# Will this change to a Trainium2 kernel pass its check?

The kernel runs 3 model parts in a row (gemma, jetmoe, whisper) on the 8 cores of one Trainium2 chip. It is written with Tile and Bass and kept as a source tree under src/, which a build step joins into one file. The check builds it, runs it in the instruction-level simulator with the race detector on, and compares the outputs with a reference. The source before the change passes.

## The change

~~~diff
--- a/src/whisper/body.py
+++ b/src/whisper/body.py
@@ -74,13 +74,12 @@
     k.vn = k.tile("w_out", "vn", [128, NF, 320])
     k.late = late_weights(k)
     order = """
-        row_tables late_constants K11 T20 T21 load_middle:0 M0 own K20 residual1 norms K30 load_middle:1
-        T40 K31 fold_cq
+        row_tables late_constants K11 T20 T21 M0 own K20 residual1 load_middle:0 norms K30 K31 load_middle:1 T40 fold_cq
     """
     play_units(k, order)
     k.bg.loads += k.late
     order = """
-        T41 M2 spread_cq K40 swap_k:0:4 T50 T51 K41 cross_q K50- K51- M4- v_bias- swap_cq q_tiles settle swap_k:4:6
+        T41 M2 spread_cq K40 swap_k:0:4 T50 T51 cross_q K41 K50- swap_cq K51- M4- v_bias- q_tiles settle swap_k:4:6
     """
     play_units(k, order)
     k.kv_banks[:] = KV_BANKS[1]
~~~

## Review

The diff reorders units in two order strings of src/whisper/body.py: load_middle:0 moves behind residual1, load_middle:1 behind K31, and swap_cq moves ahead of K51, M4 and v_bias. What surrounds these strings in body.py, and which names does it bind for play_units, load_middle and swap_cq?

~~~text
$ cat -n src/whisper/body.py | sed -n '40,110p'
40	    q_tiles=cross_q_tiles, qc_tile=cross_qc_tile, swap_v=swap_v, cross_scores=cross_scores,
41	    cross_softmax=cross_softmax, norm=cross_norm, turn_cross=cross_transpose, spread_norm=cross_spread,
42	)
43	def first_stages(k):
44	    first_vectors(k)
45	    small_loads(k)
46	def connect(k):
47	    received = k.received_tiles()
48	    k.ex = open_exchange(k, received, SENDS, 1, "b", patient=False)
49	    k.seen = [t for t in received if t is not k.OUT]
50	def self_attention(k, finish):
51	    k.nc.scalar.preload_act_table_set("natural_log_exp_and_others")
52	    k.lnA, out = feature_columns(k, "tokens", k.rowsA, "lnA", "lnA", F32, NK)
53	    ln1_normalize(k)
54	    out()
55	    keep_warm(k, 5, 4)
56	    ln1_transpose(k)
57	    finish()
58	    keep_warm(k, 2, 4)
59	    constants(k)
60	    qkv_bias(k)
61	    out = residual_columns(k)
62	    project_qkv(k, 0)
63	    project_qkv(k, 1)
64	    out()
65	    more_constants(k)
66	    evacuate_qk(k)
67	    order = """
68	        swap_c project:2 turn T00 T01 scores:0 scores:1 take_v k_bias K00a K01a warm:2:0 softmax:0 softmax:1
69	        turn_p:0:1 warm:1:0 mix:0:1 gather_O K00b turn_c load_next T10 scores:2 T11 softmax:2 K01b K10 turn_p:2
70	        warm:1:4 mix:2 gather_C
71	    """
72	    play_units(k, order)
73	def keys(k):
74	    k.vn = k.tile("w_out", "vn", [128, NF, 320])
75	    k.late = late_weights(k)
76	    order = """
77	        row_tables late_constants K11 T20 T21 load_middle:0 M0 own K20 residual1 norms K30 load_middle:1
78	        T40 K31 fold_cq
79	    """
80	    play_units(k, order)
81	    k.bg.loads += k.late
82	    order = """
83	        T41 M2 spread_cq K40 swap_k:0:4 T50 T51 K41 cross_q K50- K51- M4- v_bias- swap_cq q_tiles settle swap_k:4:6
84	    """
85	    play_units(k, order)
86	    k.kv_banks[:] = KV_BANKS[1]
87	    second_residual(k)
88	def values(k):
89	    k.bg.rate = 2
90	    order = """
91	        V00 V01 V10 V11 settle swap_v:0:2 cross_scores:0 qc_tile cross_softmax:0
92	        V20 V21 settle swap_v:2:3 cross_scores:1 cross_softmax:1
93	    """
94	    play_units(k, order)
95	    k.nc.scalar.preload_act_table_set("gelu_apprx_tanh_and_others")
96	    order = """
97	        V30 V31 settle swap_v:3:4 V40- V41- settle swap_v:4:5 norm:0 V50- V51- settle swap_v:5:6
98	        turn_cross:0:0 turn_cross:1:0 turn_cross:0:1 turn_cross:1:1 warm:1:6
99	    """
100	    play_units(k, order)
101	    cross_mix(k, [(g, f) for g in range(2) for f in range(4)] + [(0, 4), (1, 4)])
102	    play_units(k, "norm:1 spread_norm warm:1:6")
103	    cross_mix(k, [(0, 5), (1, 5)], last=True)
104	    cross_out(k)
105	    gather_cmix(k)
106	def mlp_and_output(k, collect, stores):
107	    keep_warm(k, 6, 6)
108	    fold_up(k, (0, 1, 2))
109	    co_projection(k, lambda: keep_warm(k, 2, 3))
110	    fold_up(k, (3, 4))
~~~

body.py lines 76-84 show the old orders and lines 40-42 end a table from unit names to functions; the lines did not show load_middle's or swap_cq's binding. The trailing dash in K50- also needs its meaning. Where over src/ are the functions of these unit names, play_units, settle, swap, load_middle and kv_banks defined and used?

~~~text
$ grep -rnE 'load_middle|swap_cq|def play_units|settle|swap_k|kv_banks|KV_BANKS|cross_qc_tile|cross_q\b|fold_cq|def cross_q|residual1|spread_cq' src
src/jetmoe/body.py:139:    k.ex.settle()
src/whisper/body.py:12:from src.whisper.cross_kv import kv_units, swap_k, swap_v
src/whisper/body.py:13:from src.whisper.cross_q import cross_q, cross_q_tiles, cross_qc_tile, fold_cq, spread_cq, swap_cq
src/whisper/body.py:16:from src.whisper.plan import KV_BANKS
src/whisper/body.py:23:def play_units(k, order):
src/whisper/body.py:30:def load_middle(k, n):
src/whisper/body.py:32:def settle_units(k):
src/whisper/body.py:33:    k.bg.settle()
src/whisper/body.py:38:    gather_C=gather_mixC, residual1=first_residual, residual2=second_residual, load_middle=load_middle,
src/whisper/body.py:39:    settle=settle_units, fold_cq=fold_cq, spread_cq=spread_cq, cross_q=cross_q, swap_cq=swap_cq, swap_k=swap_k,
src/whisper/body.py:40:    q_tiles=cross_q_tiles, qc_tile=cross_qc_tile, swap_v=swap_v, cross_scores=cross_scores,
src/whisper/body.py:77:        row_tables late_constants K11 T20 T21 load_middle:0 M0 own K20 residual1 norms K30 load_middle:1
src/whisper/body.py:78:        T40 K31 fold_cq
src/whisper/body.py:83:        T41 M2 spread_cq K40 swap_k:0:4 T50 T51 K41 cross_q K50- K51- M4- v_bias- swap_cq q_tiles settle swap_k:4:6
src/whisper/body.py:86:    k.kv_banks[:] = KV_BANKS[1]
src/whisper/body.py:91:        V00 V01 V10 V11 settle swap_v:0:2 cross_scores:0 qc_tile cross_softmax:0
src/whisper/body.py:92:        V20 V21 settle swap_v:2:3 cross_scores:1 cross_softmax:1
src/whisper/body.py:97:        V30 V31 settle swap_v:3:4 V40- V41- settle swap_v:4:5 norm:0 V50- V51- settle swap_v:5:6
src/whisper/body.py:118:    k.ex.settle()
src/whisper/cross_q.py:7:def fold_cq(k):
src/whisper/cross_q.py:19:def spread_cq(k):
src/whisper/cross_q.py:25:def cross_q(k):
src/whisper/cross_q.py:33:def swap_cq(k):
src/whisper/cross_q.py:39:def cross_q_tiles(k):
src/whisper/cross_q.py:45:def cross_qc_tile(k):
src/whisper/cross_kv.py:6:from src.whisper.plan import KV_BANKS
src/whisper/cross_kv.py:65:    k.kv_banks = list(KV_BANKS[0])
src/whisper/cross_kv.py:67:        k.kv_banks.append(k.kv_banks.pop(0))
src/whisper/cross_kv.py:68:        return k.kv_banks[-1]
src/whisper/cross_kv.py:82:def swap_k(k, lo, hi):
src/whisper/plan.py:27:KV_BANKS = ([2, 3, 4], [6, 7])
src/schedule.py:34:        gemma.ex_out.settle()
src/gemma/body.py:76:    k.ex.settle()
src/common/order.py:26:        self.settle()
src/common/order.py:31:    def settle(self):
src/common/exchange.py:25:                self._settle_oldest()
src/common/exchange.py:95:    def _settle_oldest(self):
src/common/exchange.py:103:            self._settle_oldest()
src/common/exchange.py:104:    def settle(self):
src/common/exchange.py:106:            self._settle_oldest()
~~~

The grep gave the bindings: play_units at body.py:23, load_middle at body.py:30, swap_cq at cross_q.py:33, settle into k.bg at body.py:33, kv_banks rotating at cross_kv.py:65-68. The moved swap_cq and cross_q, and the folded buffers, sit in cross_q.py. What does each unit allocate, write and read there, and in which banks and tags?

~~~text
$ cat -n src/whisper/cross_q.py | sed -n '1,75p'
1	import concourse.bass as bass
2	from src.common.hw import ACT, DVE, F32
3	from src.common.products import accumulate, product, scaled_sum, take, turned
4	from src.common.vectors import split_high_low
5	from src.whisper.columns import token_stats
6	from src.whisper.config import CW, NA, NB, NK, T, TC
7	def fold_cq(k):
8	    nc = k.nc
9	    rows = k.psum("cq_rows", [2, CW])
10	    pairs = [(k.lnB[:, a, 0:2], k.w_cq[:, a, :]) for a in range(NK)] + [(k.second[:], k.b_cq[:])]
11	    accumulate(nc, rows[:], pairs)
12	    full = k.tile("tokens", "cqrows", [2, CW], F32)
13	    take(nc, DVE, full[:], rows[:])
14	    k.cq_rows = k.tile("tokens", "cqrows_hilo", [2, 2, CW])
15	    split_high_low(nc, [k.cq_rows[:, n, :] for n in range(2)], full[:])
16	    k.row_of = k.tile("tokens", "row_of", [2, 2, T])
17	    for n in range(2):
18	        take(nc, DVE, k.row_of[:, n, :], k.c.ident[0:2, n : n + 1].broadcast_to([2, T]))
19	def spread_cq(k):
20	    ps = k.psum("cq_spread", [T, 2, CW])
21	    for n in range(2):
22	        accumulate(k.nc, ps[:, n, :], [(k.row_of[:, n, :], k.cq_rows[:, part, :]) for part in range(2)])
23	    k.cq_gb = k.tile("tokens", "cq_gb", [T, 2, CW], F32)
24	    take(k.nc, ACT, k.cq_gb[:], ps[:])
25	def cross_q(k):
26	    ps = k.psum("cq", [T, CW])
27	    accumulate(k.nc, ps[:], [(k.X1[:, a, :], k.w_cq[:, a, :]) for a in range(NK)])
28	    minus_mean, rstd = token_stats(k, k.ST1, "ln2")
29	    tmp = k.tile("tokens", "cq_tmp", [T, CW], F32)
30	    scaled_sum(k.nc, tmp[:], k.cq_gb[:, 0, :], minus_mean, ps[:])
31	    k.cq = k.tile("tokens", "cq", [T, CW])
32	    scaled_sum(k.nc, k.cq[:], tmp[:], rstd, k.cq_gb[:, 1, :])
33	def swap_cq(k):
34	    def moves(parity):
35	        at = (128, 0)[parity]
36	        half = slice(32 * parity, 32 * parity + 32)
37	        return [(flip, [(k.cqc[:, half], k.cq[:, at : at + 32])]) for flip in (1, 0)]
38	    k.ex.pair(moves)
39	def cross_q_tiles(k):
40	    pt = turned(k, "cqT", [k.cq[:, bass.ds(k.o_at, 128)]])[:, 0, :]
41	    for tile, n, tokens in ((k.QA, NA, slice(0, NA)), (k.QB, NB, slice(NA, T))):
42	        for h in range(2):
43	            p = slice(64 * h, 64 * h + 64)
44	            take(k.nc, DVE, tile[p, n * h : n * h + n], pt[p, tokens])
45	def cross_qc_tile(k):
46	    ptc = k.psum("cqcT", [64, TC])
47	    product(k.nc, ptc[:], k.cqc[:], k.c.ident[:T, bass.ds(k.t_at, TC)])
48	    take(k.nc, DVE, k.QC[0:64, 2 * NB : 120], ptc[:])
~~~

The grep placed kv_units, the bank rotation (lines 65-68) and swap_k (line 82) in src/whisper/cross_kv.py, and kv_units there builds the K, T and M units whose places the diff touches. Which tiles, tags, banks and loads does each unit take, and how do T, M and K units depend on one another?

~~~text
$ cat -n src/whisper/cross_kv.py | sed -n '1,80p'
1	from src.common.hw import ACT, ALU, BF16, DVE, F32, P, ts
2	from src.common.order import Background
3	from src.common.products import accumulate, combine, take, take_shifted, transpose_all
4	from src.common.vectors import feature_blocks
5	from src.whisper.config import HF, NF, NK
6	from src.whisper.plan import KV_BANKS
7	from src.whisper.vectors import vector_units
8	def frames(f):
9	    return slice(P * f, P * f + P)
10	def transposes(k, f, half):
11	    def unit():
12	        ps = k.psum("memT", [P, 5, P], BF16, half)
13	        mem = feature_blocks(k.mem[f][:], NK)[:, ts(half, 5), :]
14	        last = transpose_all(k.nc, k.c.ident[:], [(ps[:, a, :], mem[:, a, :]) for a in range(5)])
15	        dst = k.memT[:, 5 * half : 5 * half + 5, frames(f)]
16	        return last, lambda: take(k.nc, (DVE, ACT)[half], dst, ps[:])
17	    return unit
18	def k_heads(k, f, n, bank):
19	    cell = {}
20	    dst, bias = k.kn[:, HF * n + P * f : HF * n + P * f + P], k.b_ckf[:, n : n + 1]
21	    cols = slice(192 * n, 192 * n + 128)
22	    def multiply(half):
23	        pairs = [(k.w_ck[half][:, a, cols], k.memT[:, 5 * half + a, frames(f)]) for a in range(5)]
24	        return accumulate(k.nc, cell["ps"][:], pairs, start=half == 0, stop=half == 1)
25	    def first():
26	        cell["ps"] = k.psum(bank(), [P, P])
27	        return multiply(0), None
28	    def second():
29	        last, ps = multiply(1), cell["ps"]
30	        return last, lambda: take_shifted(k.nc, (DVE, ACT)[n], dst, ps[:], bias)
31	    def whole():
32	        first()
33	        return second()
34	    return first, second, whole
35	def k_middle(k, f, bank):
36	    def unit():
37	        ps = k.psum(bank(), [P, P])
38	        for a in range(NK):
39	            for b in range(2):
40	                k.nc.tensor.matmul(
41	                    ps[64 * b : 64 * b + 64, :], lhsT=k.w_ck[a // 5][:, a % 5, 128:192],
42	                    rhs=k.memT[:, a, frames(f + b)], start=a == 0, stop=a == NK - 1,
43	                )
44	        def out():
45	            for b in range(2):
46	                rows = slice(64 * b, 64 * b + 64)
47	                take_shifted(k.nc, ACT, k.kco[0:64, frames(f + b)], ps[rows, :], k.b_ckf[rows, 2:3])
48	        return None, out
49	    return unit
50	def v_frames(k, f, bank):
51	    cell = {}
52	    def multiply(half):
53	        pairs = [(k.memT[:, a, frames(f)], k.w_cv[a // 5][:, a % 5, :]) for a in range(5 * half, 5 * half + 5)]
54	        return accumulate(k.nc, cell["ps"][:], pairs, start=half == 0, stop=half == 1)
55	    def first():
56	        cell["ps"] = k.psum(bank(), [P, 320])
57	        return multiply(0), None
58	    def second():
59	        last, ps = multiply(1), cell["ps"]
60	        return last, lambda: combine(k.nc, k.vn[:, f, :], ps[:], k.b_cvb[:], ALU.add)
61	    return first, second
62	def kv_units(k):
63	    k.kco = k.tile("vectors", "kco", [P, HF])
64	    k.b_ckf = k.tile("vectors", "b_ckf", [P, 3], F32)
65	    k.kv_banks = list(KV_BANKS[0])
66	    def bank():
67	        k.kv_banks.append(k.kv_banks.pop(0))
68	        return k.kv_banks[-1]
69	    units = dict(zip(("k_bias", "norms", "own", "v_bias"), vector_units(k, bank)))
70	    for f in range(NF):
71	        v = v_frames(k, f, bank)
72	        for n in range(2):
73	            units[f"T{f}{n}"] = transposes(k, f, n)
74	            for part, unit in zip(("a", "b", ""), k_heads(k, f, n, bank)):
75	                units[f"K{f}{n}{part}"] = unit
76	            units[f"V{f}{n}"] = v[n]
77	        if f % 2 == 0:
78	            units[f"M{f}"] = k_middle(k, f, bank)
79	    return Background(k.stream, units, reads)
80	def reads(name):
~~~

The grep placed play_units at body.py:23 and load_middle at body.py:30, the interpreter of the changed strings and a unit that moved. What does a trailing dash mean in a unit name, and what does load_middle issue?

~~~text
$ cat -n src/whisper/body.py | sed -n '1,42p'
1	from src.common.exchange import open_exchange
2	from src.common.hw import F32
3	from src.common.order import play
4	from src.common.products import keep_warm
5	from src.common.vectors import feature_columns
6	from src.whisper.columns import residual, residual_columns
7	from src.whisper.config import NF, NK
8	from src.whisper.cross_attn import (
9	    co_projection, cross_mix, cross_norm, cross_out, cross_scores, cross_softmax, cross_spread, cross_transpose,
10	    gather_cmix,
11	)
12	from src.whisper.cross_kv import kv_units, swap_k, swap_v
13	from src.whisper.cross_q import cross_q, cross_q_tiles, cross_qc_tile, fold_cq, spread_cq, swap_cq
14	from src.whisper.loads import first_loads, first_vectors, late_weights, next_loads, small_loads
15	from src.whisper.mlp import exchange_partials, final_residual, fold_up, gather_output, mlp, reduce_columns
16	from src.whisper.plan import KV_BANKS
17	from src.whisper.self_attn import (
18	    evacuate_qk, evacuate_v, gather_mixC, gather_mixO, ln1_normalize, ln1_transpose, o_projection, project_qkv,
19	    self_mix, self_mix_transpose, self_scores, self_softmax, self_transposes, self_transposes_c, swap_c,
20	)
21	from src.whisper.vectors import constants, late_constants, mask, more_constants, qkv_bias, row_tables
22	SENDS = 20
23	def play_units(k, order):
24	    play(k, order, STAGES, background=k.bg)
25	def first_residual(k):
26	    k.res1 = residual(k, k.xb, 4, 0, "x1")
27	    o_projection(k, lambda: play_units(k, "K21 T30"), lambda: play_units(k, "T31"))
28	def second_residual(k):
29	    k.res2 = residual(k, k.x1f, 5, 2, "x2", more=6)
30	def load_middle(k, n):
31	    k.stream.behind(k.middle_loads[n], k.bg.last)
32	def settle_units(k):
33	    k.bg.settle()
34	STAGES = dict(
35	    warm=keep_warm, more_constants=more_constants, row_tables=row_tables, late_constants=late_constants,
36	    load_next=next_loads, swap_c=swap_c, project=project_qkv, take_v=evacuate_v, turn=self_transposes, turn_c=self_transposes_c,
37	    scores=self_scores, softmax=self_softmax, turn_p=self_mix_transpose, mix=self_mix, gather_O=gather_mixO,
38	    gather_C=gather_mixC, residual1=first_residual, residual2=second_residual, load_middle=load_middle,
39	    settle=settle_units, fold_cq=fold_cq, spread_cq=spread_cq, cross_q=cross_q, swap_cq=swap_cq, swap_k=swap_k,
40	    q_tiles=cross_q_tiles, qc_tile=cross_qc_tile, swap_v=swap_v, cross_scores=cross_scores,
41	    cross_softmax=cross_softmax, norm=cross_norm, turn_cross=cross_transpose, spread_norm=cross_spread,
42	)
~~~

Body.py line 31 showed that load_middle hangs middle_loads[n] behind k.bg.last, and cross_kv.py line 79 makes k.bg a Background from src/common/order.py; line 23 of body.py did not show the dash. Possible hazards: the load's anchor may change to a unit that does not follow the last reader of the old bytes, PSUM banks of evacuations held in the queue, and a pair exchange inserted before v_bias. How do play and Background treat the dash, last, reads and settle?

~~~text
$ cat -n src/common/order.py | sed -n '1,80p'
1	def run(steps, count=None):
2	    while count is None or count > 0:
3	        try:
4	            next(steps)
5	        except StopIteration:
6	            return
7	        if count is not None:
8	            count -= 1
9	def play(k, order, stages, steps=(), background=None):
10	    for word in order.split():
11	        name, *args = word.rstrip("*-").split(":")
12	        if name in steps:
13	            run(steps[name], None if word.endswith("*") else 1)
14	        elif background is not None and name in background.units:
15	            background.unit(name, load=not word.endswith("-"))
16	        else:
17	            stages[name](k, *(int(arg) if arg.isdigit() else arg for arg in args))
18	class Background:
19	    def __init__(self, stream, units, reads):
20	        self.stream, self.units, self.reads = stream, units, reads
21	        self.evacuate, self.pending, self.last = None, None, None
22	        self.loads, self.rate = [], 1
23	    def unit(self, name, load=True):
24	        assert self.pending not in self.reads(name), (self.pending, name)
25	        last, evacuate = self.units.pop(name)()
26	        self.settle()
27	        self.evacuate, self.pending, self.last = evacuate, name, last or self.last
28	        if self.loads and load:
29	            self.stream.behind(self.loads[: self.rate], self.last)
30	            del self.loads[: self.rate]
31	    def settle(self):
32	        if self.evacuate:
33	            self.evacuate()
34	        self.evacuate, self.pending = None, None
~~~

Order.py lines 23-33 showed that a unit's evacuation is emitted after the next unit's matmuls or at a settle, and the dash (line 15) skips a background load. Hence fold_cq now runs with T40 pending instead of K31, cross_q with T51 pending instead of K41, and swap_cq with K50 pending. Which PSUM banks do plan.py's tags cq_rows, cq, memT and the rotating KV_BANKS take?

~~~text
$ cat -n src/whisper/plan.py | sed -n '1,75p'
1	from src.common.arena import SLOT, area
2	REGIONS = dict(
3	    frames=area("D3"),
4	    memT=area("H0"),
5	    w_cv=area("D2", SLOT, 6400),
6	    frames_last=area("D0", 4768, SLOT),
7	    w_v=area("D2", 0, 3840),
8	    more=area("D2", 3840, 4352),
9	    vectors=area("F", 0, 11264),
10	    w_cq=area("H2", 19520, 3200),
11	    w_out=area("H1"),
12	    w_down=area("C", 0, 12800),
13	    probs=area("D1"),
14	    far=area("F G", 13920, 10656),
15	    near=area("A B", 0, 5120),
16	    tokens=area("H2", 0, 19520),
17	    x1=area("C", 12800, 5184),
18	    x2=area("D0", 4768 + SLOT, 5472),
19	)
20	BANKS = dict(
21	    lnA=5, hT=7, hT_act=5, b_qkv=2, x_columns=3, qk=6, v=7, qkT=5, qkcT=7, scores=(6, 5, 7), pT=6, mix=5,
22	    x_new=(5, 6), gram=7,
23	    memT=(0, 1), cq_rows=0, cq_spread=5, cq=7, cqT=7, cqcT=5,
24	    cross_scores=(0, 3), cross_pT=(0, 1, 3, 4), norm=0, cross_mix=(2, 5),
25	    up_rows=4, up=(0, 1, 2, 3, 4), down=(7, 5, 0), token_row=6, x_rows=7, reduced=4,
26	)
27	KV_BANKS = ([2, 3, 4], [6, 7])
~~~

Plan.py lines 21-23 put cq_rows in bank 0 and memT half 0 in bank 0, so T40 (half 0, cross_kv.py line 12) is pending in bank 0 when fold_cq claims it; cq is bank 7 against memT half 1 in bank 1. The weight now lies on what a claim on an occupied bank does. Where does src/ define psum, stream.behind and middle_loads, and which pools or tile releases serve them?

~~~text
$ grep -rnE 'def psum|BANKS|def behind|middle_loads|tile_pool|alloc_tile_pool|release\(|def place|psum_tensor|space=|\.ex\.pair|def pair|overlap' src
src/jetmoe/down.py:6:from src.jetmoe.plan import CUT_BANKS, DOWN_BANKS, TURN_BANKS
src/jetmoe/down.py:9:    return Sums(k.bank, DOWN_BANKS, CAP, STRIDE)
src/jetmoe/down.py:31:    if which not in CUT_BANKS[g]:
src/jetmoe/down.py:33:    b, sums = CUT_BANKS[g][which], down_sums(k)
src/jetmoe/down.py:34:    at, n = DOWN_BANKS[b]
src/jetmoe/down.py:43:    nc.tensor.wait_ge(p.cut[g], len(CUT_BANKS[g]))
src/jetmoe/down.py:44:    if g and TURN_BANKS[g] == TURN_BANKS[g - 1]:
src/jetmoe/down.py:46:    for u, b in enumerate(TURN_BANKS[g]):
src/jetmoe/down.py:56:    src, dst = k.bank[TURN_BANKS[g][u]][:].bitcast(BF16)[:, 0 : n * P], k.y_send[i][:, u, at : at + n * P]
src/jetmoe/body.py:2:from src.common.hw import ACT, AF, DVE, N_BANKS, N_CORES, P, POOL
src/jetmoe/body.py:83:        done(p.upped, N_BANKS, k.sg, k.hT)
src/jetmoe/layer.py:1:from src.common.hw import BF16, F32, N_BANKS, N_CORES, P
src/jetmoe/layer.py:9:from src.jetmoe.plan import BANKS, REGIONS
src/jetmoe/layer.py:12:        super().__init__(program, "jetmoe", out, REGIONS, BANKS)
src/jetmoe/layer.py:23:        self.bank = self.map.hold(range(N_BANKS), [P, 512])
src/jetmoe/shared.py:1:from src.common.hw import ACT, AF, ALU, BF16, N_BANKS, N_CORES, P, ts
src/jetmoe/shared.py:54:    return k.bank[N_BANKS - 1][:, 512 - DSL : 512]
src/jetmoe/plan.py:41:BANKS = dict(route=6, weigh=7)
src/jetmoe/plan.py:42:DOWN_BANKS = ((0, 3), (3, 3), (6, 2), (8, 2), (10, 3), (13, 3))
src/jetmoe/plan.py:43:CUT_BANKS = ({DVE: 0, ACT: 1}, {DVE: 2, ACT: 3}, {DVE: 4}, {ACT: 5})
src/jetmoe/plan.py:44:TURN_BANKS = ((6, 7), (0, 1), (2, 3), (4, 5))
src/jetmoe/plan.py:45:SUM_BANKS = ({DVE: 2, ACT: 3}, {DVE: 6, ACT: 7}, {ACT: 0}, {ACT: 1})
src/jetmoe/plan.py:46:LATE_BANKS = (0, 1)
src/jetmoe/routed.py:1:from src.common.hw import AF, ALU, N_BANKS, P, ts
src/jetmoe/routed.py:41:    freed_by_act = {(0, PER_BANK * b): lambda b=b: wait(p.gated, b + 1) for b in range(N_BANKS)}
src/jetmoe/routed.py:64:    in_turn(p.filled, [(k.nc.vector, multiply(b, *span), p.upped) for b, span in enumerate(sums.spans)], N_BANKS)
src/jetmoe/combine.py:6:from src.jetmoe.plan import SUM_BANKS
src/jetmoe/combine.py:10:    width, (_, at) = GROUPS[g][1] * P // len(SUM_BANKS[g]), in_batch(g)
src/jetmoe/combine.py:11:    for n, (which, b) in enumerate(SUM_BANKS[g].items()):
src/whisper/body.py:16:from src.whisper.plan import KV_BANKS
src/whisper/body.py:31:    k.stream.behind(k.middle_loads[n], k.bg.last)
src/whisper/body.py:86:    k.kv_banks[:] = KV_BANKS[1]
src/whisper/cross_q.py:38:    k.ex.pair(moves)
src/whisper/cross_kv.py:6:from src.whisper.plan import KV_BANKS
src/whisper/cross_kv.py:65:    k.kv_banks = list(KV_BANKS[0])
src/whisper/cross_kv.py:87:    k.ex.pair(moves)
src/whisper/cross_kv.py:95:    k.ex.pair(moves)
src/whisper/layer.py:5:from src.whisper.plan import BANKS, REGIONS
src/whisper/layer.py:8:        super().__init__(program, "whisper", out, REGIONS, BANKS)
src/whisper/plan.py:20:BANKS = dict(
(62 lines in all)
~~~

The truncated list showed whisper/layer.py line 8 passing REGIONS and BANKS up to a base class (and jetmoe/layer.py line 23 calling self.map.hold), but it did not show psum's definition or middle_loads' setting. In src/common, where are psum, the map, hold and stream.behind defined?

~~~text
$ grep -rnE 'def (psum|tile|hold|behind|pair|claim|take_bank|bank|place|put)\b|tile_pool|release|min_join|class .*:$|tile_from|open_psum' src/common
src/common/sync.py:4:class Semaphores:
src/common/sync.py:41:class Signals:
src/common/arena.py:31:class Arena:
src/common/arena.py:37:    def place(self, owner, lo, hi, name, shape, dtype):
src/common/arena.py:42:    def release(self, owner):
src/common/arena.py:44:    def bank(self, bank, shape, dtype, name):
src/common/arena.py:50:class Map:
src/common/arena.py:54:    def tile(self, region, name, shape, dtype=BF16):
src/common/arena.py:63:            self.arena.release((self.layer, region))
src/common/arena.py:67:    def hold(self, banks, shape, dtype=F32):
src/common/arena.py:74:    def bank(self, use, shape, dtype=F32, turn=0):
src/common/stream.py:5:class Load(NamedTuple):
src/common/stream.py:13:class Stream:
src/common/stream.py:31:    def behind(self, loads, after):
src/common/order.py:18:class Background:
src/common/constants.py:5:class Constants:
src/common/vectors.py:29:class TokenRow:
src/common/ring.py:4:class Piece(NamedTuple):
src/common/ring.py:7:class Ring:
src/common/ring.py:38:class Sums:
src/common/ring.py:56:class Reader:
src/common/exchange.py:12:class Exchange:
src/common/exchange.py:62:    def pair(self, moves, beside=()):
src/common/exchange.py:101:    def release(self, tile):
src/common/program.py:6:class Program:
src/common/program.py:16:class Layer:
src/common/program.py:23:    def tile(self, region, name, shape, dtype=BF16):
src/common/program.py:25:    def psum(self, use, shape, dtype=F32, turn=0):
src/common/topology.py:6:class Core:
~~~

The result located Arena.bank and Map.bank in src/common/arena.py at lines 44 and 74, Layer.psum in program.py line 25, Stream.behind in stream.py line 31, and Exchange.pair in exchange.py line 62. The claim of cq_rows on bank 0 against the pending T40 decides. What does Arena.bank do with a bank that another tensor still occupies, and is a release emitted?

~~~text
$ cat -n src/common/arena.py | sed -n '28,85p'
28	    assert at + size <= whole, (names, at, size)
29	    return sum(AREAS[name] for name in order[:first]) + at, size
30	assert sum(AREAS.values()) <= SBUF_BYTES
31	class Arena:
32	    def __init__(self, sbuf, psum):
33	        self.sbuf, self.psum = sbuf, psum
34	        self.live = []
35	        self.held = {}
36	        self.banks = 0
37	    def place(self, owner, lo, hi, name, shape, dtype):
38	        for a, b, other, tile in self.live:
39	            assert hi <= a or b <= lo, f"{owner} {name} [{lo}, {hi}) would land on {other} {tile} [{a}, {b})"
40	        self.live.append((lo, hi, owner, name))
41	        return self.sbuf.tile(list(shape), dtype, name=f"{owner[0]}_{name}", offset=lo)
42	    def release(self, owner):
43	        self.live = [one for one in self.live if one[2] != owner]
44	    def bank(self, bank, shape, dtype, name):
45	        n = -(-prod(shape[1:]) * BYTES[dtype] // BANK)
46	        taken = self.held.keys() & set(range(bank, bank + n))
47	        assert not taken, f"{name} on banks {taken}, which {self.held} hold"
48	        self.banks += 1
49	        return self.psum.tile(list(shape), dtype, name=f"{name}_{self.banks}", offset=bank * BANK)
50	class Map:
51	    def __init__(self, arena, layer, regions, banks=()):
52	        self.arena, self.layer, self.regions, self.banks = arena, layer, regions, dict(banks)
53	        self.used = dict.fromkeys(regions, 0)
54	    def tile(self, region, name, shape, dtype=BF16):
55	        (base, size), at = self.regions[region], self.used[region]
56	        n = (prod(shape[1:]) * BYTES[dtype] + GRAIN - 1) // GRAIN * GRAIN
57	        assert at + n <= size, f"{self.layer} {region} is full at {name}: {at} + {n} > {size}"
58	        self.used[region] = at + n
59	        return self.arena.place((self.layer, region), base + at, base + at + n, name, shape, dtype)
60	    def free(self, *regions):
61	        for region in regions:
62	            self.used[region] = 0
63	            self.arena.release((self.layer, region))
64	    def close(self):
65	        self.free(*self.regions)
66	        self.let_go()
67	    def hold(self, banks, shape, dtype=F32):
68	        tiles = [self.arena.bank(bank, shape, dtype, f"{self.layer}_held") for bank in banks]
69	        self.arena.held |= dict.fromkeys(banks, self.layer)
70	        return tiles
71	    def let_go(self, *banks):
72	        for bank in banks or [bank for bank, layer in self.arena.held.items() if layer == self.layer]:
73	            del self.arena.held[bank]
74	    def bank(self, use, shape, dtype=F32, turn=0):
75	        banks = self.banks[use] if isinstance(use, str) else use
76	        bank = banks if isinstance(banks, int) else banks[turn % len(banks)]
77	        return self.arena.bank(bank, shape, dtype, f"{self.layer}_{use if isinstance(use, str) else 'bank'}")
~~~

Arena.py lines 44-49 showed no release: a bank is claimed by psum.tile with an explicit offset, and only a held bank is refused. So the Tile library decides whether cq_rows waits for T40's tile in bank 0 or supersedes it. Where in lib/concourse does a pool tile taken at an offset meet older overlapping tiles?

~~~text
$ grep -rnE 'overlap|[Rr]eleased|stale|use.after|offset: .*None|offset is not None|[Dd]eadlock' lib/concourse/tile.py
(library or docs, not printed)
~~~

The grep in lib/concourse/tile.py pointed to lines 78-93 and 751-780, which mention a deadlock for slot state and for collectives; it did not show the rule for an offset tile over an older tile. Do the pages in docs/ state when such a new tile waits, and what a later read of the older tile, here T40's evacuation, comes to?

~~~text
$ grep -rnE 'offset=|same (bytes|slot|bank|memory)|[Dd]eadlock|[Rr]eleased?\b.*(tile|slot)|(tile|slot).*[Rr]eleased?\b|last (use|access|read)' docs
(library or docs, not printed)
~~~

In 02-tile.md, line 48 holds back the first write of a tile placed by offset until earlier-written tiles on those bytes are used for the last time, line 246 has the release of a tile depend on all that access it, and line 206, on manual_schedule regions, has the compile stop in a deadlock when an instruction needs a pool slot and nothing but a later instruction of its own engine frees it. T40 and cq_rows share bank 0. Manual order was not read, so a cycle is only likely. Does the check find this cycle?

## Verdict

1. The change puts T40 directly before fold_cq; in the old order K31 stood between them (body.py lines 77-78). It also moves load_middle, K41 and swap_cq.
2. Order.py lines 23-33 emit a unit's evacuation only after the next background unit's matmuls, or at settle. K31 formerly emitted T40's evacuation before fold_cq. fold_cq is a stage and settles nothing, so T40's evacuation now comes after fold_cq, when T41 is played.
3. T40 is memT half 0, in bank 0, and cq_rows is bank 0 (plan.py line 23; cross_kv.py line 12; arena.py lines 74-77). Arena.bank refuses only held banks, so the claim goes through.
4. The first cq_rows matmul waits for the release of T40's tile, which waits for its evacuation on DVE (cross_kv.py line 16). On DVE, fold_cq's take of cq_rows (cross_q.py line 13) is written ahead of that evacuation and waits for the matmul. This closes a cycle if the written order is kept, which is likely but was not read.
5. cross_q with T51 pending is closed for banks: cq is 7, memT half 1 is 1.
6. Open: the anchor and old bytes of load_middle (middle_loads and stream.behind unread), the exchange order of swap_cq (pair unread), and the reads assertion (reads unread). Each weighs less than the cycle in step 4.

Forecast: deadlock.

## The check

~~~text
tile_stack_gemma_jetmoe_whisper_b.py: 50 modules, 3230 lines
E   concourse.bass_interp.DeadlockException: Deadlock detected!
E   Tile whisper_cq_rows_160_9577 (needed by I-9578, InstMatmult from src/common/products.py:6) is waiting for a slot of tag 'offset=0 bytes=2048 bufs=1 align_bytes=32' of pool 'psum' (bufs=1); all of that tag's slots are held by whisper_memT_159_9570.
E   If the tiles on a line above must be live at the same time, raise bufs= for their tag or give some of them another tag.
E   If tiles on the same bytes must be live at the same time, give one of them other bytes, for example with offset= or a larger ring window.
Core 0 deadlocked waiting for tile slot whisper_cq_rows_160_9577 (space=PSUM, bytes=262144, tag=Some("offset=0 bytes=2048 bufs=1 align_bytes=32_psum_98")) in I-9578
(cores stuck: [0]; every core's waits and its program are in check.log)
1 failed
~~~

## Finding the cause

The check stopped at the build: cq_rows waits for bank 0 at offset 0, held by memT_159, as steps 2 to 4 of the verdict had it. Still open are middle_loads, stream.behind, swap_cq's exchange and the dependence set. Which lines of src/whisper set middle_loads, and which define exchange-related swaps?

~~~text
$ grep -rnE 'middle_loads|late_weights|behind\(|k\.cqc\b|k\.ex\.|bg\.last|free\(' src/whisper
src/whisper/cross_attn.py:71:    k.ex.gather(k.CO[:], k.cmixO[:])
src/whisper/cross_attn.py:72:    k.ex.gather(k.CM[:], k.cmixC[:])
src/whisper/body.py:14:from src.whisper.loads import first_loads, first_vectors, late_weights, next_loads, small_loads
src/whisper/body.py:31:    k.stream.behind(k.middle_loads[n], k.bg.last)
src/whisper/body.py:75:    k.late = late_weights(k)
src/whisper/body.py:110:    k.stream.behind(k.bg.loads, k.mark["x2s"])
src/whisper/body.py:114:    mlp(k, lambda: k.ex.in_arms(collect()))
src/whisper/body.py:117:    k.ex.settle()
src/whisper/cross_q.py:37:        return [(flip, [(k.cqc[:, half], k.cq[:, at : at + 32])]) for flip in (1, 0)]
src/whisper/cross_q.py:38:    k.ex.pair(moves)
src/whisper/cross_q.py:47:    product(k.nc, ptc[:], k.cqc[:], k.c.ident[:T, bass.ds(k.t_at, TC)])
src/whisper/cross_kv.py:87:    k.ex.pair(moves)
src/whisper/cross_kv.py:95:    k.ex.pair(moves)
src/whisper/mlp.py:94:    k.ex.scatter_rows(k.Y3[:], k.y3[:].rearrange("p j t -> p (j t)"))
src/whisper/mlp.py:104:    k.ex.to_root([(lambda rank: k.OUT[:, rank, :], k.yc[:], [k.OUT[:]])])
src/whisper/columns.py:49:    k.ex.gather(ST[:], st[:])
src/whisper/columns.py:50:    k.mark[name + "s"] = k.ex.last_trigger
src/whisper/columns.py:56:    k.ex.everyone(
src/whisper/self_attn.py:44:    k.ex.pair(moves, beside=k.beside)
src/whisper/self_attn.py:88:    k.ex.gather(k.MO[:], k.mixO[:])
src/whisper/self_attn.py:90:    k.ex.everyone(k.MC[:], k.mixC[:], "R (s q) t -> S (R s) q t", sizes=dict(s=16, q=2))
src/whisper/loads.py:49:    k.middle_loads = [[mem(4), mem(5)], halves(k.w_cv, wcv)]
src/whisper/loads.py:52:def late_weights(k):
src/whisper/loads.py:55:    k.middle_loads[0].insert(1, load(k.w_cq, runs(ins["w_cq"][:, :])))
~~~

The grep put middle_loads at src/whisper/loads.py lines 49-55, with mem(4), w_cq and mem(5) in the first group and w_cv in the second, and it showed k.ex.pair as the exchange of swap_cq. Onto which tiles and regions do these loads write?

~~~text
$ cat -n src/whisper/loads.py | sed -n '10,62p'
10	    pieces = [(k.rowsA[n : n + 1], row(ins[s][:])) for n, s in enumerate(("g_a", "b_a"))]
11	    pieces += [(k.b_qkv[:, n], row(ins["b_" + s][:])) for n, s in enumerate("qkv")]
12	    k.stream.aside(*pieces, (k.b_ck[:], row(ins["b_ck"][:])))
13	def small_loads(k):
14	    ins = k.ins
15	    k.rowsB = k.tile("vectors", "rowsB", [4, D])
16	    k.rowsO = k.tile("vectors", "rowsO", [3, CW])
17	    k.b_cv = k.tile("vectors", "b_cv_row", [1, 320])
18	    k.b_cq = k.tile("vectors", "b_cq_row", [1, CW])
19	    k.b_up = k.tile("vectors", "b_up_row", [1, UP])
20	    rows = [(k.rowsB[n : n + 1], row(ins[s][:])) for n, s in enumerate(("g_c", "b_c", "g_m", "b_m"))]
21	    loads = [Load([k.rowsB], rows)]
22	    rest = [(k.rowsO[n : n + 1], row(ins[s][:])) for n, s in enumerate(("b_o", "b_co", "b_down"))]
23	    rest += [(k.b_cv[:], row(ins["b_cv"][:])), (k.b_cq[:], row(ins["b_cq"][:])), (k.b_up[:], row(ins["b_up"][:]))]
24	    k.stream.section("small", [*loads, Load([k.rowsO, k.b_cv, k.b_cq, k.b_up], rest)])
25	def first_loads(k, after):
26	    ins, tile = k.ins, k.tile
27	    k.w_qkv = [tile(region, "w_" + n, [P, NK, CW]) for n, region in (("q", "memT"), ("k", "memT"), ("v", "w_v"))]
28	    k.w_oC = tile("w_v", "w_oC", [P, 2, CW])
29	    k.mem = [tile("frames", f"mem{f}", [P, D]) for f in range(3)]
30	    k.w_ck = [tile("frames", f"w_ck{n}", [P, 5, 320]) for n in range(2)]
31	    k.kn = tile("frames", "kn", [P, 2 * HF])
32	    k.memT = tile("memT", "memT", [P, NK, HF])
33	    k.w_cv = [tile("w_cv", f"w_cv{n}", [P, 5, 320]) for n in range(2)]
34	    k.mem += [tile("memT", "mem3", [P, D])] + [tile("frames_last", f"mem{f}", [P, D]) for f in (4, 5)]
35	    k.w_oO = tile("frames_last", "w_oO", [P, N_CORES, CW])
36	    memr = tiles_of(ins["mem"][:, :])
37	    wck, wcv = runs(ins["w_ck"][:, :]), runs(ins["w_cv"][:, :])
38	    wo = ins["w_o"][:, :].rearrange("(i r) c -> r i c", r=320)
39	    def mem(f):
40	        return load(k.mem[f], memr[:, f])
41	    def halves(tiles, src):
42	        return [load(t, src[:, 5 * n : 5 * n + 5]) for n, t in enumerate(tiles)]
43	    qkv = [load(w, runs(ins["w_" + s][:, :])) for w, s in zip(k.w_qkv, "qkv")]
44	    mid = ins["w_o"][:, :].rearrange("(i r) c -> i r c", r=320)[:, 128:192].rearrange("i (s q) c -> i s (q c)", q=2)
45	    w_o = [Load([k.w_oO], [(k.w_oO[:, 0::2], wo[0:128]), (k.w_oO[:, 1::2], wo[192:320])])]
46	    w_o += [load(k.w_oC, mid, k.w_oC[:].rearrange("p q c -> p (q c)"))]
47	    k.stream.section("ld_whisper", [*qkv, mem(0), *halves(k.w_ck, wck), mem(1)], after=after)
48	    k.next_loads = [mem(2), *w_o, mem(3)]
49	    k.middle_loads = [[mem(4), mem(5)], halves(k.w_cv, wcv)]
50	def next_loads(k):
51	    k.stream.section("ld_whisper2", k.next_loads, after=k.mark["swapped"], in_flight=lambda i: IN_FLIGHT)
52	def late_weights(k):
53	    ins = k.ins
54	    k.w_cq = k.tile("w_cq", "w_cq", [P, NK, CW])
55	    k.middle_loads[0].insert(1, load(k.w_cq, runs(ins["w_cq"][:, :])))
56	    k.w_coO = k.tile("w_out", "w_coO", [P, N_CORES, CW])
57	    k.w_coC = k.tile("w_out", "w_coC", [64, 4, CW])
58	    wco = ins["w_co"][:, :].rearrange("(i r) c -> r i c", r=320)
59	    k.w_up = k.tile("w_out", "w_up_sb", [P, NK, UP])
60	    k.w_down = k.tile("w_down", "w_down_sb", [P, NM, D])
61	    wd = runs(ins["w_down"][:, :])
62	    co = [(k.w_coO[:, 0::2], wco[0:128]), (k.w_coO[:, 1::2], wco[192:320]), (k.w_coC[:], wco[128:192])]
~~~

The grep in src/common named Stream.behind at stream.py line 31, which load_middle calls with k.bg.last. Both moved loads now hang behind a later instruction than before. What does behind make the load wait for, and on which engine is the load issued?

~~~text
$ cat -n src/common/stream.py | sed -n '1,60p'
1	from typing import NamedTuple
2	from src.common.hw import SP, engine
3	from src.common.sync import section, start_after
4	SLOTS = 24
5	class Load(NamedTuple):
6	    tiles: list
7	    pieces: list
8	def load(tile, src, dst=None):
9	    return Load([tile], [(tile[:] if dst is None else dst, src)])
10	def load_in_steps(tile, src, step):
11	    cuts = [slice(i, i + step) for i in range(0, src.shape[1], step)]
12	    return Load([tile], [(tile[:, cut], src[:, cut]) for cut in cuts])
13	class Stream:
14	    def __init__(self, tc, sems):
15	        self.tc, self.nc, self.sems = tc, tc.nc, sems
16	        self.slots = sems.ring("load", SLOTS)
17	        self.turn = 0
18	    def section(self, name, loads, after=None, in_flight=lambda i: SLOTS):
19	        sync, pieces, count = self.nc.sync, [], [0] * SLOTS
20	        with section(self.tc, name, after) as done:
21	            for tiles, parts in loads:
22	                for dst, src in parts:
23	                    slot, self.turn = self.turn, (self.turn + 1) % SLOTS
24	                    count[slot] += 16
25	                    i, at = len(pieces), (self.slots[slot], count[slot])
26	                    done(*at, *tiles)
27	                    pieces.append(at)
28	                    if i >= in_flight(i):
29	                        sync.wait_ge(*pieces[i - in_flight(i)])
30	                    sync.dma_start(out=dst, in_=src).then_inc(at[0], 16)
31	    def behind(self, loads, after):
32	        for n, (dst, src) in enumerate(piece for _, pieces in loads for piece in pieces):
33	            start = self.nc.sync.dma_start(out=dst, in_=src)
34	            if n == 0:
35	                start_after(self.tc, start.ins, after, "keep bulk loads out of the exchange's way")
36	    def aside(self, *pieces):
37	        for dst, src in pieces:
38	            self.nc.scalar.dma_start(out=dst, in_=src)
39	    def store(self, *pieces, which=SP):
40	        for dst, src in pieces:
41	            engine(self.nc, which).dma_start(out=dst, in_=src)
~~~

The earlier grep named Exchange.pair at src/common/exchange.py line 62, and swap_cq uses it; the change moves swap_cq ahead of K51, M4 and v_bias. What order does pair impose on its sends and waits?

~~~text
$ cat -n src/common/exchange.py | sed -n '12,91p'
12	class Exchange:
13	    def __init__(self, tc, block, spare, sends, patient):
14	        self.tc, self.block, self.patient = tc, block, patient
15	        self.cc = block.__enter__()
16	        slots = list(self.cc.sems)[spare:]
17	        self.arrivals, self.lanes = slots[:sends], slots[sends:]
18	        self.unread = []
19	    def _begin(self, tracked):
20	        lane = None
21	        if tracked:
22	            lane = self.lanes.pop(0)
23	            self.lanes.append(lane)
24	            while self.patient and any(u[0] is lane for u in self.unread):
25	                self._settle_oldest()
26	        return self.arrivals.pop(0), lane
27	    def _sent(self, lane=None, count=0, srcs=()):
28	        if lane is not None:
29	            self.unread.append((lane, count, list(srcs)))
30	        if self.block is not None:
31	            self.block.__exit__(None, None, None)
32	            self.block = None
33	    def meet(self, *outs):
34	        self.cc.wait_entry_barrier(synchronizes=[o[:] for o in outs])
35	        self._sent()
36	    def everyone(self, dst, src, repeat=None, tracked=True, later=False, **pattern):
37	        arrived, lane = self._begin(tracked)
38	        if repeat is not None:
39	            pattern["repeat"] = repeat
40	        inc = self.cc.remote_dma_broadcast_einops(dst, src, remote_sem=arrived, local_sem=lane, **pattern)
41	        self._sent(lane, self.tc.nc.gpsimd.remote_dma_broadcast_local_sem_inc, [src])
42	        if later:
43	            return arrived, inc, dst
44	        self.arrive((arrived, inc, dst))
45	    def gather(self, dst, src):
46	        self.everyone(dst, src, _pattern("R p -> S p R", src))
47	    def gather_rows(self, dst, src):
48	        self.everyone(dst, src, _pattern("R p -> S (R p)", src))
49	    def gather_in_turn(self, dst, src):
50	        self.everyone(dst, src, _pattern("R i -> S (i R)", src))
51	    def scatter(self, dst, src, **how):
52	        return self.everyone(dst, src, rearrange=_pattern("R (S i) -> S i R", src), **how)
53	    def scatter_rows(self, dst, src, **how):
54	        sizes = dict(i=src.shape[0] // N_CORES)
55	        return self.everyone(dst, src, rearrange=_pattern("R (S i) -> S (R i)", src), sizes=sizes, **how)
56	    def scatter_blocks(self, dst, src, **how):
57	        i, blocks = src.shape[0] // N_CORES, src.rearrange("p (c f) -> p c f", c=N_CORES)
58	        return self.everyone(dst, blocks, rearrange="R (S i) c f -> S (c i) R f", sizes=dict(i=i), **how)
59	    def arrive(self, arrival):
60	        slot, inc, dst = arrival
61	        self.cc.wait_inc(slot, inc, acquire=[dst])
62	    def pair(self, moves, beside=()):
63	        arrived, lane = self._begin(True)
64	        share = 16 // len(moves(0))
65	        for core in arms(self.tc, [POOL]):
66	            self.cc.remote_dma_fused(
67	                [
68	                    core.transfer(core.rank ^ flip, range(n * share, (n + 1) * share), pieces, arrived)
69	                    for n, (flip, pieces) in enumerate(moves(core.rank % 2))
70	                ],
71	                local_sem=lane,
72	            )
73	            for issue in beside:
74	                issue(core)
75	        every = [piece for parity in range(2) for _, pieces in moves(parity) for piece in pieces]
76	        self._sent(lane, 16, [src for _, src in every])
77	        self.cc.wait_inc(arrived, 16, acquire=[dst for dst, _ in every])
78	    def to_root(self, parts, everyone=False):
79	        self.in_arms(self.sends_to_root(parts, everyone))
80	        self._sent()
81	    def in_arms(self, issue):
82	        for core in arms(self.tc, [POOL]):
83	            issue(core)
84	    def sends_to_root(self, parts, everyone=False):
85	        arrivals = [self._begin(False)[0] for _ in parts]
86	        def issue(core):
87	            for arrived, (slot, src, landing) in zip(arrivals, parts):
88	                if core.rank or everyone:
89	                    how = dict(dma_engine_mask=core.engines_to(0), **core.target(0))
90	                    self.cc.remote_dma(slot(core.rank), src, remote_sem=arrived, local_sem=None, **how)
91	            for arrived, (slot, src, landing) in zip(arrivals, parts):
~~~

Earlier lines of cross_kv.py ended at line 80, where reads begins; Background.unit (order.py line 24) asserts with it against the pending unit. Which units does reads list for T, K, M and V, and do swap_k and swap_v settle anything?

~~~text
$ cat -n src/whisper/cross_kv.py | sed -n '78,100p'
78	            units[f"M{f}"] = k_middle(k, f, bank)
79	    return Background(k.stream, units, reads)
80	def reads(name):
81	    return {f"T{name[1]}{half}" for half in range(2)} if name[0] in "KMV" else set()
82	def swap_k(k, lo, hi):
83	    at = slice(P * lo, P * hi)
84	    def moves(parity):
85	        other = (1 - parity) * HF
86	        return [(1, [(k.kx[:, at], k.kn[:, other + P * lo : other + P * hi]), (k.kcr[0:64, at], k.kco[0:64, at])])]
87	    k.ex.pair(moves)
88	def swap_v(k, lo, hi):
89	    tiles = range(lo, hi)
90	    def moves(parity):
91	        own, other = (0, 192) if parity == 0 else (192, 0)
92	        to_sibling = [(k.vr[:, f, 0:128], k.vn[:, f, other : other + 128]) for f in tiles]
93	        to_sibling += [(k.vr[:, f, 128:192], k.vn[:, f, 128:192]) for f in tiles]
94	        return [(1, to_sibling), (0, [(k.vo[:, f, :], k.vn[:, f, own : own + 128]) for f in tiles])]
95	    k.ex.pair(moves)
~~~

The lines answered the open points: behind anchors a group's first piece by start_after; reads lists only a unit's own T units; pair sends through the POOL arms and then declares the arrivals with wait_inc, naming the received buffers in acquire=; mem(4) lies in frames_last and w_cv in region w_cv. These lines show no second cycle. Does a settle between T40 and fold_cq let the build and the run go through?

The message names whisper_cq_rows_160, needed by a matmul of products.py line 6, waiting for the PSUM slot at offset 0 that whisper_memT_159 holds. plan.py line 23 gives cq_rows and memT half 0 bank 0. The changed first order in keys ends in T40 fold_cq, where K31 formerly stood between. Background.unit (order.py lines 23-28) keeps T40's evacuation pending until the next unit or settle, and fold_cq is neither. The cq_rows matmul therefore waits for the release of T40's tile, which needs its take on DVE (cross_kv.py line 16). That take is emitted only in T41, after fold_cq's own DVE take (cross_q.py line 13), which waits for the matmul. The move of T40 to just before fold_cq set it off.

~~~diff
--- a/src/whisper/body.py
+++ b/src/whisper/body.py
@@ -74,7 +74,7 @@
     k.vn = k.tile("w_out", "vn", [128, NF, 320])
     k.late = late_weights(k)
     order = """
-        row_tables late_constants K11 T20 T21 M0 own K20 residual1 load_middle:0 norms K30 K31 load_middle:1 T40 fold_cq
+        row_tables late_constants K11 T20 T21 M0 own K20 residual1 load_middle:0 norms K30 K31 load_middle:1 T40 settle fold_cq
     """
     play_units(k, order)
     k.bg.loads += k.late
~~~

The build likely gets past cq_rows, since settle emits T40's evacuation on DVE before fold_cq's take, and the kernel likely passes. The moved loads, cross_q and swap_cq keep their new places. The remaining risk is an ordering of the moved loads or exchange that no read line has shown.

~~~text
tile_stack_gemma_jetmoe_whisper_b.py: 50 modules, 3230 lines
Relative error of output 0 in the simulator: 8.000e-03
Relative error of output 1 in the simulator: 9.049e-03
Relative error of output 2 in the simulator: 1.021e-02
1 passed
~~~

## Why

The changed order in keys() of src/whisper/body.py plays T40 directly before fold_cq. Background.unit in src/common/order.py leaves a unit's evacuation pending until the next unit or a settle, and fold_cq is neither. In src/whisper/plan.py, memT half 0 (T40's tile) and cq_rows both take PSUM bank 0. The build stopped with a deadlock: a matmul needed whisper_cq_rows_160, while whisper_memT_159 held the slot. Adding only settle between T40 and fold_cq made the check pass, which ties the failure to the pending evacuation. The message does not name DVE, so the cycle through the order of the two DVE takes is inferred, not isolated. In these runs, the build failed where fold_cq came with T40's bank-0 evacuation still pending, and held where K31 or settle had emitted that evacuation first.

Read before the verdict: src/whisper/body.py:40-110, src/whisper/cross_q.py:1-75, src/whisper/cross_kv.py:1-80, src/whisper/body.py:1-42, src/common/order.py:1-80, src/whisper/plan.py:1-75, src/common/arena.py:28-85.
